# Will this change to a Trainium2 kernel pass its check?

The kernel runs 3 model parts in a row (bertb, ebf, cerebras) on the 8 cores of one Trainium2 chip. It is written with Tile and Bass and kept as a source tree under src/, which a build step joins into one file. The check builds it, runs it in the instruction-level simulator with the race detector on, and compares the outputs with a reference. The source before the change passes.

## The change

~~~diff
--- a/src/common/exchange.py
+++ b/src/common/exchange.py
@@ -55,5 +55,5 @@
         if arm.logical % N_CORE == 0:
             for r in range(N_CORE):
                 k.nc.gpsimd.wait_ge(k.s.rx[f"probe{i}{r}"], engines(r))
-                k.nc.gpsimd.nop()
+                k.nc.gpsimd.nop().then_inc(k.s.first['probe_nop'], 1)
 
--- a/src/common/sems.py
+++ b/src/common/sems.py
@@ -15,7 +15,7 @@
     done: tuple
 ATT = ("sc", "mx", "nm", "rw", "rc", "st", "ex", "av", "mv")
 RX = ("mix0a", "mix0b", "mix0c", "key0", "key1", "val0", "val1", "hand", "seg2", "mix2a", "mix2b", "row2a", "row2b", "sum2a", "sum2b", "out0", "out1", "out2a", "out2b", "kv_free", "hand_free", "cer_free") + tuple(f"probe{i}{r}" for i in range(3) for r in range(8))
-FIRST = ("pid", "wk", "wq", "wv", "x0", "x1", "x2", "x3", "x4", "vec", "row", "rows0", "xpad", "own", "bcast", "bcast0", "pbpad", "row1", "row2", "vec2", "xs2", "ebf_bias0", "ebf_bias1", "probe_sent")
+FIRST = ("pid", "wk", "wq", "wv", "x0", "x1", "x2", "x3", "x4", "vec", "row", "rows0", "xpad", "own", "bcast", "bcast0", "pbpad", "row1", "row2", "vec2", "xs2", "ebf_bias0", "ebf_bias1", "probe_sent", "probe_nop")
 def alloc(tc):
     new = tc.alloc_semaphore
     return Sems(
--- a/src/schedule.py
+++ b/src/schedule.py
@@ -51,6 +51,8 @@
 def bertb(k, pid):
     nc, s, t = k.nc, k.s, k.t
     n = consts.emit(nc, s, Counts(), k.arena, t)
+    nc.gpsimd.wait_ge(s.dve, 4)
+    exchange.probe(k, 0)
     early = [u for u in k.u.values() if not u.after]
     stream.load(nc, s, early[:6])
     load.rows_sync(k)
@@ -62,13 +64,15 @@
     ebf_load.position_bias(k)
     n = project.frames(k, n)
     n = project.emit(k, n)
+    k.nc.gpsimd.wait_ge(s.pe, bertb_plan.PE_ATTEND)
+    exchange.probe(k, 1)
     n = project.half_of_b(k, n)
     n = attend_order.emit(k, n)
     n = ffn.pads(k, n)
     n = mix.send_segs(k, n)
     n = mix.send_rest(k, n)
     padded = n.pool
-    exchange.probe(k, 0)
+    exchange.probe(k, 2)
     n = ffn.zero_rows(k, n)
     load.late_sync(k)
     ebf_load.rows(k, n.pool)
@@ -129,7 +133,6 @@
     exchange.close(k, n, k.s.done[0])
     return n
 def cerebras(k, n, pid):
-    exchange.probe(k, 1)
     n = cer_load.masks(k, n)
     cer_load.residual(k, pid)
     n = cer_project.emit(k, n)
@@ -137,7 +140,6 @@
     n = cer_out.emit(k, n)
     n = cer_mlp.emit(k, n)
     exchange.collect(k, "out1", ebf_output.SENDS, k.s.done[1], k.dram["y1"])
-    exchange.probe(k, 2)
     for i in range(2):
         n = cer_mlp.total(k, n, i)
         cer_output.send(k, n, i)
~~~

## Review

The diff moves three exchange.probe calls and adds a then_inc on probe_nop. From the first hunk: how does probe send, which semaphores does it increment and wait on, and which memory does it read and write?

~~~text
$ cat -n src/common/exchange.py | sed -n '1,75p'
1	from concourse import replica_groups as groups
2	N_CORE = 8
3	ARRIVED = 16
4	def scatter(k, out, in_, sem, pattern):
5	    k.nc.gpsimd.remote_dma_broadcast_einops(out, in_, remote_sem=k.s.rx[sem], local_sem=k.s.tx, rearrange=pattern)
6	def gather(k, out, in_, sem, pattern, **sizes):
7	    k.nc.gpsimd.remote_dma_broadcast_einops(out, in_, remote_sem=k.s.rx[sem], local_sem=k.s.tx, repeat=pattern, sizes=sizes or None)
8	def grant(k, sem, pe=0, dve=0):
9	    if pe:
10	        k.nc.gpsimd.wait_ge(k.s.pe, pe)
11	    if dve:
12	        k.nc.gpsimd.wait_ge(k.s.dve, dve)
13	    k.nc.gpsimd.remote_sem_update_broadcast(remote_sem=k.s.rx[sem], local_sem=k.s.granted)
14	def granted(k, sem):
15	    k.nc.gpsimd.wait_ge(k.s.rx[sem], ARRIVED)
16	def arms(k):
17	    for arm in k.nc.gpsimd.switch_core_id(n=128):
18	        rank = arm.logical % N_CORE
19	        phys = groups.logical_to_physical_core_id(arm.logical - rank)
20	        to = type(arm.pa).from_phys(phys)
21	        mask = groups.get_dma_mask_from_physical(arm.pa.phys, phys)
22	        def send(out, in_, sem):
23	            k.nc.gpsimd.remote_dma(
24	                out_ap=out, in_ap=in_, remote_sem=k.s.rx[sem], local_sem=k.s.sent, pid=to.pnc, routing_id=to.rid, dma_engine_mask=mask
25	            )
26	        yield rank, send
27	def collect(k, sem, count, done, buffer):
28	    k.nc.gpsimd.clobber_nop([k.nc.gpsimd.lower_ap(buffer[:])])
29	    for arm in k.nc.gpsimd.switch_core_id(n=128):
30	        if arm.logical % N_CORE == 0:
31	            k.nc.gpsimd.wait_ge(k.s.rx[sem], count * sum(engines(r) for r in range(N_CORE)))
32	    k.nc.gpsimd.nop().then_inc(done, 1)
33	def close(k, n, done):
34	    for sem, count in ((k.s.pe, n.pe), (k.s.act, n.act), (k.s.dve, n.dve)):
35	        k.nc.gpsimd.wait_ge(sem, count)
36	    k.nc.gpsimd.nop().then_inc(done, 1)
37	def leave(k, broadcasts, sends):
38	    for arm in k.nc.gpsimd.switch_core_id(n=128):
39	        k.nc.gpsimd.wait_ge(k.s.sent, engines(arm.logical % N_CORE) * sends)
40	    k.nc.gpsimd.wait_ge(k.s.tx, ARRIVED * broadcasts)
41	    k.nc.gpsimd.wait_ge(k.s.granted, ARRIVED * 3)
42	def engines(rank):
43	    return 16 if rank < 4 else 8
44	def probe(k, i):
45	    for arm in k.nc.gpsimd.switch_core_id(n=128):
46	        rank = arm.logical % N_CORE
47	        phys = groups.logical_to_physical_core_id(arm.logical - rank)
48	        to = type(arm.pa).from_phys(phys)
49	        mask = groups.get_dma_mask_from_physical(arm.pa.phys, phys)
50	        k.nc.gpsimd.remote_dma(
51	            out_ap=k.t["par"][rank : rank + 1, 5 + i : 6 + i], in_ap=k.t["par"][0:1, 4:5], remote_sem=k.s.rx[f"probe{i}{rank}"], local_sem=k.s.first["probe_sent"], pid=to.pnc, routing_id=to.rid, dma_engine_mask=mask
52	        )
53	        k.nc.gpsimd.wait_ge(k.s.first["probe_sent"], engines(rank) * (i + 1))
54	    for arm in k.nc.gpsimd.switch_core_id(n=128):
55	        if arm.logical % N_CORE == 0:
56	            for r in range(N_CORE):
57	                k.nc.gpsimd.wait_ge(k.s.rx[f"probe{i}{r}"], engines(r))
58	                k.nc.gpsimd.nop()
~~~

Lines 50-58 of src/common/exchange.py answer: probe i sends par[0:1, 4:5] to row rank, column 5+i of par, signals probe_sent and a per-rank probe semaphore, waits on the first, and on core 0 waits on the second. Following par from there: which lines write or read par, and which others use the probe names?

~~~text
$ grep -rnE '\bpar\b|probe|"par"' src
src/ebf/norm_in.py:9:    norm.stats(nc, s, n.dve, n.pool, halves(x), t["stat"], LOC, 16, EPS, t["par"], shift=False)
src/ebf/hand.py:13:    norm.stats(nc, s, n.dve, n.pool, halves(x), t["stat"], m, 0, EPS, t["par"], shift=False)
src/ebf/mlp.py:11:    norm.stats(nc, s, n.dve, n.pool, x, t["stat"], OWN, 0, EPS, t["par"], shift=False)
src/ebf/merge.py:41:        nc.vector.tensor_scalar(t["pairT"][:, :, edge], t["pairT"][:, :, edge], t["par"][:, side : side + 1], None, ALU.mult).then_inc(s.dve, 1)
src/ebf/gate.py:52:    nc.gpsimd.tensor_tensor(t["var_g"][:, 1:2], t["var_g"][:, 0:1], t["par"][0:LOC, 4:5], ALU.pow).then_inc(s.pool, 1)
src/ebf/gate.py:75:        nc.vector.tensor_scalar(t["uT"][:, :, edge], t["uT"][:, :, edge], t["par"][:, side : side + 1], None, ALU.mult).then_inc(s.dve, 1)
src/schedule.py:71:    exchange.probe(k, 0)
src/schedule.py:132:    exchange.probe(k, 1)
src/schedule.py:140:    exchange.probe(k, 2)
src/common/norm.py:4:def stats(nc, s, dve, pool, x, stat, m, base, eps, par, shift=True):
src/common/norm.py:10:    rstd(nc, s, dve + 3, pool, stat, m, base, eps, par)
src/common/norm.py:13:def rstd(nc, s, dve, pool, stat, m, base, eps, par):
src/common/norm.py:18:    nc.gpsimd.tensor_tensor(col(RSTD), col(VAR), par[0:m, 4:5], ALU.pow).then_inc(s.pool, 1)
src/common/consts.py:13:            ("par", [128, 8], F32, 3840),
src/common/consts.py:26:    nc.vector.memset(t["par"][:, 4:5], -0.5).then_inc(s.dve, 1)
src/common/consts.py:34:    par, row, bit = t["par"], t["id_row"], t["bit"]
src/common/consts.py:44:    nc.vector.tensor_copy(par[:, 0:1], index[:, 1:2]).then_inc(s.dve, 1)
src/common/consts.py:45:    nc.vector.tensor_scalar(par[:, 1:2], index[:, 1:2], -1.0, 1.0, ALU.mult, ALU.add).then_inc(s.dve, 1)
src/common/consts.py:46:    nc.vector.tensor_scalar(par[:, 2:3], index[:, 0:1], 0.5, None, ALU.is_gt).then_inc(s.dve, 1)
src/common/consts.py:47:    nc.vector.tensor_scalar(par[:, 3:4], index[:, 0:1], 6.5, None, ALU.is_lt).then_inc(s.dve, 1)
src/common/exchange.py:44:def probe(k, i):
src/common/exchange.py:51:            out_ap=k.t["par"][rank : rank + 1, 5 + i : 6 + i], in_ap=k.t["par"][0:1, 4:5], remote_sem=k.s.rx[f"probe{i}{rank}"], local_sem=k.s.first["probe_sent"], pid=to.pnc, routing_id=to.rid, dma_engine_mask=mask
src/common/exchange.py:53:        k.nc.gpsimd.wait_ge(k.s.first["probe_sent"], engines(rank) * (i + 1))
src/common/exchange.py:57:                k.nc.gpsimd.wait_ge(k.s.rx[f"probe{i}{r}"], engines(r))
src/common/sems.py:17:RX = ("mix0a", "mix0b", "mix0c", "key0", "key1", "val0", "val1", "hand", "seg2", "mix2a", "mix2b", "row2a", "row2b", "sum2a", "sum2b", "out0", "out1", "out2a", "out2b", "kv_free", "hand_free", "cer_free") + tuple(f"probe{i}{r}" for i in range(3) for r in range(8))
src/common/sems.py:18:FIRST = ("pid", "wk", "wq", "wv", "x0", "x1", "x2", "x3", "x4", "vec", "row", "rows0", "xpad", "own", "bcast", "bcast0", "pbpad", "row1", "row2", "vec2", "xs2", "ebf_bias0", "ebf_bias1", "probe_sent")
src/cerebras/mlp.py:21:    norm.rstd(nc, s, dve + 1, pool, stat, 128, base, EPS, t["par"])
src/cerebras/project.py:32:    nc.vector.tensor_scalar(t["qb2"][:], t["qb_raw"][:, 0:128], t["par"][:, 1:2], None, ALU.mult).then_inc(s.dve, 1)
src/cerebras/project.py:34:    nc.vector.scalar_tensor_tensor(t["qb2"][:], t["qb_raw"][:, 128:256], t["par"][:, 0:1], t["qb2"][:], ALU.mult, ALU.add).then_inc(s.dve, 1)
src/cerebras/plan.py:14:FROM_BEFORE = ("ident", "ones", "vec", "par", "stat", "hand_all", "rows2", "bqk2")
src/cerebras/load.py:24:    nc, s, mask, par = k.nc, k.s, k.t["mask"], k.t["par"]
src/cerebras/load.py:32:    nc.vector.tensor_scalar(mask[:, 2, :], mask[:, 0, :], par[:, 1:2], None, ALU.mult).then_inc(s.dve, 1)
src/cerebras/load.py:34:    nc.vector.scalar_tensor_tensor(mask[:, 2, :], mask[:, 1, :], par[:, 0:1], mask[:, 2, :], ALU.mult, ALU.add).then_inc(s.dve, 1)
src/bertb/project.py:50:    mask = k.t["par"][0:rows, 0:1].bitcast(U32).unsqueeze(1).broadcast_to([rows, i, 64])
src/bertb/project.py:111:    nc, s, par = k.nc, k.s, k.t["par"]
src/bertb/project.py:120:        keep = par[0:64, 1 - half : 2 - half]
src/bertb/attend.py:92:        nc.vector.tensor_scalar(t["kept"][:, half, 0:nq], rinv, t["par"][0:64, 1 - half : 2 - half], None, ALU.mult).then_inc(s.dve, 1)
src/bertb/norms.py:14:    norm.rstd(nc, s, n.dve + 3, n.pool, stat, 64, 0, EPS, k.t["par"])
src/bertb/norms.py:27:    norm.stats(nc, s, n.dve, n.pool, x1, t["stat"], 120, 16, EPS, t["par"], shift=False)
src/bertb/norms.py:59:    norm.stats(nc, s, n.dve, n.pool, ps, t["stat"], 120, 16, EPS, t["par"], shift=False)
~~~

The grep shows the -0.5 memset of par column 4 at src/common/consts.py line 26 and par at offset 3840. From those lines: which place in the dve count does that memset hold, against the new wait_ge(s.dve, 4), and does emit also write columns 5 to 7?

~~~text
$ cat -n src/common/consts.py | sed -n '1,75p'
1	from concourse import bass
2	from src.common import arena as A
3	from src.common.types import ALU, BF16, F32, U32
4	def tensors(arena):
5	    return A.table(
6	        arena, A.CONST, A.DIAG,
7	        [
8	            ("ident", [128, 128], BF16, 0),
9	            ("flip", [128, 128], BF16, 256),
10	            ("ones", [128, 512], BF16, 512),
11	            ("vec", [128, 384], F32, 1536),
12	            ("vec_rows", [128, 3, 128], BF16, 3072),
13	            ("par", [128, 8], F32, 3840),
14	            ("pid", [128, 1], U32, 3872),
15	            ("id_row", [128, 2], BF16, 3904),
16	            ("bit", [128, 1], U32, 3936),
17	            ("stat", [128, 32], F32, 3968),
18	        ],
19	    )
20	def load_id(nc, s, t):
21	    nc.sync.dma_start(out=t["pid"][0:1], in_=bass.AP(nc.partition_id_tensor, 0, [[1, 1], [1, 1]])).then_inc(s.first["pid"], 16)
22	def emit(nc, s, n, arena, t):
23	    nc.vector.memset(t["rows0"][:], 0.0).then_inc(s.dve, 1)
24	    nc.vector.memset(t["vec_rows"][:], 0.0).then_inc(s.dve, 1)
25	    nc.vector.memset(t["ones"][:], 1.0).then_inc(s.dve, 1)
26	    nc.vector.memset(t["par"][:, 4:5], -0.5).then_inc(s.dve, 1)
27	    nc.gpsimd.memset(t["ident"][:], 0.0).then_inc(s.pool, 1)
28	    nc.gpsimd.memset(t["flip"][:], 0.0).then_inc(s.pool, 1)
29	    nc.gpsimd.wait_ge(s.pool, n.pool + 2)
30	    for name, base, step, width in (("ident", 0, -1, 128), ("flip", -119, 1, 128)):
31	        nc.gpsimd.affine_select(
32	            out=t[name][:], in_=t[name][:], compare_op=ALU.not_equal, fill=1.0, base=base, pattern=[[step, width]], channel_multiplier=1
33	        ).then_inc(s.pool, 1)
34	    par, row, bit = t["par"], t["id_row"], t["bit"]
35	    nc.vector.wait_ge(s.first["pid"], 16)
36	    nc.vector.tensor_copy(row[0:1, 0:1], t["pid"][0:1]).then_inc(s.dve, 1)
37	    nc.vector.tensor_scalar(bit[0:1], t["pid"][0:1], 1, None, ALU.bitwise_and).then_inc(s.dve, 1)
38	    nc.vector.wait_ge(s.dve, n.dve + 6)
39	    nc.vector.tensor_copy(row[0:1, 1:2], bit[0:1]).then_inc(s.dve, 1)
40	    nc.tensor.wait_ge(s.dve, n.dve + 7)
41	    index = arena.bank(7, 128, 2)
42	    nc.tensor.matmul(index, t["ones"][0:1, 0:128], row[0:1, :], start=True, stop=True).then_inc(s.pe, 1)
43	    nc.vector.wait_ge(s.pe, n.pe + 1)
44	    nc.vector.tensor_copy(par[:, 0:1], index[:, 1:2]).then_inc(s.dve, 1)
45	    nc.vector.tensor_scalar(par[:, 1:2], index[:, 1:2], -1.0, 1.0, ALU.mult, ALU.add).then_inc(s.dve, 1)
46	    nc.vector.tensor_scalar(par[:, 2:3], index[:, 0:1], 0.5, None, ALU.is_gt).then_inc(s.dve, 1)
47	    nc.vector.tensor_scalar(par[:, 3:4], index[:, 0:1], 6.5, None, ALU.is_lt).then_inc(s.dve, 1)
48	    return n._replace(pe=n.pe + 1, pool=n.pool + 4, dve=n.dve + 11)
~~~

The first hunk of src/schedule.py places probe 0 after consts.emit, and the second places probe 1 behind a wait on bertb_plan.PE_ATTEND. What stands ahead of and behind these places in bertb, and in which order are the later stages emitted?

~~~text
$ cat -n src/schedule.py | sed -n '1,80p'
1	from contextlib import ExitStack
2	from src.bertb import attend_order, ffn, load, mix, norms, output, project
3	from src.bertb import plan as bertb_plan
4	from src.cerebras import attend as cer_attend
5	from src.cerebras import fold
6	from src.cerebras import load as cer_load
7	from src.cerebras import mlp as cer_mlp
8	from src.cerebras import out as cer_out
9	from src.cerebras import output as cer_output
10	from src.cerebras import plan as cer_plan
11	from src.cerebras import project as cer_project
12	from src.common import arena as A
13	from src.common import consts, exchange, sems, stream, vec
14	from src.common.kernel import Kernel
15	from src.common.types import BF16, Counts
16	from src.ebf import attend as ebf_attend
17	from src.ebf import gate, hand, merge, mlp, norm_in, taps
18	from src.ebf import load as ebf_load
19	from src.ebf import output as ebf_output
20	from src.ebf import plan as ebf_plan
21	from src.ebf import project as ebf_project
22	def run(tc, ins, outs):
23	    nc = tc.nc
24	    with ExitStack() as stack:
25	        arena = A.Arena(nc, stack)
26	        t = consts.tensors(arena) | bertb_plan.tensors(arena) | ebf_plan.tensors(arena)
27	        early, late = t | cer_plan.early(arena), cer_plan.tensors(arena)
28	        t = early | late
29	        shapes = {"y0": [1280, 768], "y1": [768, 768], "y1_all": [256, 768], "xpad": [264, 768], "pbpad": [12, ebf_plan.PB]}
30	        dram = {name: nc.dram_tensor(f"{name}_rows", shape, BF16) for name, shape in shapes.items()}
31	        k = Kernel(nc, sems.alloc(tc), t, {}, arena, ins, dram)
32	        d0, d1 = k.s.done
33	        first = [x[:] for x in early.values()] + [arena.psum[:]] + [dram[x][:] for x in ("y1", "y1_all", "xpad", "pbpad")]
34	        with tc.tile_critical(name="bertb_ebf", done={(d0, 1): [dram["y0"][:]], (d0, 2): first}):
35	            first_loads(k)
36	            pid = nc.sync.partition_id()
37	            k.u.update(stream.place(arena, bertb_plan.units(ins) + ebf_plan.units(ins, dram["pbpad"], pid) + cer_plan.units(ins, pid)))
38	            first += [u.tensor[:] for u in k.u.values()]
39	            n = bertb(k, pid)
40	            n = ebf(k, n, pid)
41	        store(nc, tc, pid, [(outs[0][:, :], dram["y0"][:, :])])
42	        last = [x[:] for name, x in late.items() if name != "y2_all0"] + [t[name][:] for name in cer_plan.FROM_BEFORE]
43	        last += [u.tensor[:] for u in k.u.values() if u.name.startswith("cerebras")] + [arena.psum[:], dram["y1_all"][:]]
44	        with tc.tile_critical(name="cerebras", done={(d1, 1): [dram["y1"][:]], (d1, 2): [t["y2_all0"][:]], (d1, 3): last}):
45	            cerebras(k, n, pid)
46	        pairs = [(outs[2][128 * i : 128 * i + 128, :], t[f"y2_all{i}"][:]) for i in range(2)]
47	        store(nc, tc, pid, [(outs[1][:, :], dram["y1"][:, :])] + pairs)
48	def first_loads(k):
49	    consts.load_id(k.nc, k.s, k.t)
50	    load.first(k)
51	def bertb(k, pid):
52	    nc, s, t = k.nc, k.s, k.t
53	    n = consts.emit(nc, s, Counts(), k.arena, t)
54	    early = [u for u in k.u.values() if not u.after]
55	    stream.load(nc, s, early[:6])
56	    load.rows_sync(k)
57	    load.own_sync(k, pid)
58	    vec.load(nc, s, k.ins, t["vec_rows"])
59	    cer_load.columns(k, pid)
60	    load.own_last(k, pid)
61	    stream.load(nc, s, early[6:])
62	    ebf_load.position_bias(k)
63	    n = project.frames(k, n)
64	    n = project.emit(k, n)
65	    n = project.half_of_b(k, n)
66	    n = attend_order.emit(k, n)
67	    n = ffn.pads(k, n)
68	    n = mix.send_segs(k, n)
69	    n = mix.send_rest(k, n)
70	    padded = n.pool
71	    exchange.probe(k, 0)
72	    n = ffn.zero_rows(k, n)
73	    load.late_sync(k)
74	    ebf_load.rows(k, n.pool)
75	    ffn.residual(k)
76	    n = vec.transpose(nc, s, n, k.arena, t["vec_rows"], t["ident"], t["vec"], 4)
77	    n = ffn.project(k, n, padded)
78	    stream.load(nc, s, [u for u in k.u.values() if 0 < u.after <= ebf_plan.PE_PROJECT])
79	    projected = n.pe
80	    n = norms.norm_a(k, n)
~~~

Line 26 is the fourth dve increment in emit, columns 5 to 7 stay unwritten there, and bertb runs project.frames, project.emit, half_of_b, then attend_order.emit. Open hazards: a wait at PE_ATTEND that the tensor engine reaches only with later gpsimd work, a dve count reached by other increments, a semaphore clear or limit, probe arrival at core 0 before it starts, and changed queue order. What is PE_ATTEND?

~~~text
$ grep -rnE 'PE_ATTEND|PE_[A-Z]+ *=|s\.first\b|\.clear|sem_clear|barrier' src
src/ebf/project.py:43:        nc.tensor.wait_ge(s.first["row1"], 48)
src/ebf/plan.py:7:PE_NORM = before.PE_END
src/ebf/plan.py:8:PE_KEYS = PE_NORM + 2
src/ebf/plan.py:9:PE_GATE = PE_KEYS + 8
src/ebf/plan.py:10:PE_QUERIES = PE_GATE + 26
src/ebf/plan.py:11:PE_SCALE = PE_QUERIES + 6
src/ebf/plan.py:12:PE_ATTEND = PE_SCALE + 1
src/ebf/plan.py:13:PE_PROJECT = PE_ATTEND + 6
src/ebf/plan.py:14:PE_MERGE = PE_PROJECT + 9
src/ebf/plan.py:16:PE_UP = PE_NORM_M + 3
src/ebf/plan.py:17:PE_DOWN = PE_UP + 12
src/ebf/plan.py:18:PE_HAND = PE_DOWN + 1
src/ebf/plan.py:19:PE_END = PE_HAND + 2
src/ebf/plan.py:70:        return Unit(f"ebf_bias{b}", [LOC, 6, D], parts[0:2], PE_ATTEND + 2 + 4 * b, parts[2])
src/ebf/load.py:6:        nc.sync.dma_start(out=pad[:, lo:hi], in_=pb[:, src : src + hi - lo]).then_inc(s.first["pbpad"], 16)
src/ebf/load.py:7:    nc.sync.wait_ge(s.first["pbpad"], 48)
src/ebf/load.py:12:        nc.sync.dma_start(out=k.t["rows1"][0:1, col : col + 768], in_=bass.AP(k.ins[name], 0, [[768, 1], [1, 768]])).then_inc(s.first["row1"], 16)
src/common/stream.py:37:            nc.sync.dma_start(out=p.tensor[p.third[0]], in_=p.third[1]).then_inc(s.first[p.name], 16)
src/common/stream.py:41:        engine.wait_ge(s.first[p.name], 16)
src/common/consts.py:21:    nc.sync.dma_start(out=t["pid"][0:1], in_=bass.AP(nc.partition_id_tensor, 0, [[1, 1], [1, 1]])).then_inc(s.first["pid"], 16)
src/common/consts.py:35:    nc.vector.wait_ge(s.first["pid"], 16)
src/common/exchange.py:51:            out_ap=k.t["par"][rank : rank + 1, 5 + i : 6 + i], in_ap=k.t["par"][0:1, 4:5], remote_sem=k.s.rx[f"probe{i}{rank}"], local_sem=k.s.first["probe_sent"], pid=to.pnc, routing_id=to.rid, dma_engine_mask=mask
src/common/exchange.py:53:        k.nc.gpsimd.wait_ge(k.s.first["probe_sent"], engines(rank) * (i + 1))
src/common/vec.py:24:                s.first["vec"], 16
src/common/vec.py:27:    nc.tensor.wait_ge(s.first["vec"], 16 * N_DMA)
src/common/vec.py:28:    nc.tensor.wait_ge(s.first["vec2"], 64)
src/cerebras/plan.py:7:PE_PROJECT = before.PE_END
src/cerebras/plan.py:8:PE_ATTEND = PE_PROJECT + 6
src/cerebras/plan.py:9:PE_OUT = PE_ATTEND + 9
src/cerebras/plan.py:10:PE_NORM = PE_OUT + 2
src/cerebras/plan.py:11:PE_SUM = PE_NORM + 24
src/cerebras/plan.py:12:PE_END = PE_SUM + 2
src/cerebras/fold.py:30:    nc.vector.wait_ge(s.first["row2"], 64)
src/cerebras/load.py:11:            k.nc.sync.dma_start(out=row, in_=k.ins[name][bass.ds(first, 128)].unsqueeze(0)).then_inc(k.s.first["vec2"], 16)
src/cerebras/load.py:20:        nc.sync.dma_start(out=t[0:1, B_V + 128 * i : B_V + 128 * i + 128], in_=ins["cerebras_b_v"][bass.ds(first, 128)].unsqueeze(0)).then_inc(k.s.first["row2"], 16)
src/cerebras/load.py:22:        nc.sync.dma_start(out=t[0:1, col : col + COLS], in_=ins[name][:].unsqueeze(0)).then_inc(k.s.first["row2"], 16)
src/cerebras/load.py:39:    k.nc.sync.dma_start(out=k.t["xs2"][:], in_=rows).then_inc(k.s.first["xs2"], 16)
src/cerebras/out.py:10:    nc.tensor.wait_ge(s.first["xs2"], 16)
src/bertb/project.py:3:from src.bertb.plan import B_KQV, PE_ATTEND
src/bertb/project.py:45:    assert y.n.pe == PE_ATTEND
(59 lines in all)
~~~

The value in src/bertb/plan.py was cut off, but src/bertb/project.py line 45 asserts a count equal to PE_ATTEND. Followed from there: does that count fall at the end of project.emit, and does any gpsimd instruction have to issue after the new wait for the tensor engine to reach it?

~~~text
$ cat -n src/bertb/project.py | sed -n '1,80p'
1	from concourse import bass
2	from src.bertb.config import HALF, HEAD, SEG0, T
3	from src.bertb.plan import B_KQV, PE_ATTEND
4	from src.common import tables
5	from src.common.mm import accumulate, warm
6	from src.common.tally import Tally
7	from src.common.types import ACT, ALU, U32
8	CHUNKS = ((0, 512), (512, 512), (1024, 256))
9	ON_ACT = (1, 3, 5, 7)
10	def frames(k, n):
11	    nc, s, t = k.nc, k.s, k.t
12	    nc.gpsimd.wait_ge(s.pool, n.pool)
13	    for name in ("qa", "ka", "kb", "qb"):
14	        nc.gpsimd.memset(t[name][64:128, :], 0.0).then_inc(s.pool, 1)
15	    nc.gpsimd.wait_ge(s.pool, n.pool + 4)
16	    for head in range(2):
17	        nc.gpsimd.memset(t["vab"][:, :, head, HEAD:], 1.0).then_inc(s.pool, 1)
18	    nc.gpsimd.wait_ge(s.pool, n.pool + 6)
19	    for name in ("ka", "kb"):
20	        nc.gpsimd.memset(t[name][64:65, :], 1.0).then_inc(s.pool, 1)
21	    return n._replace(pool=n.pool + 8)
22	def emit(k, n):
23	    y = Tally(k, n)
24	    tables.load(k, tables.LOG_EXP)
25	    k.nc.tensor.wait_ge(k.s.pool, 4)
26	    warm(k, 6, 5)
27	    tiles = {}
28	    for i in range(4):
29	        tile(k, y, tiles, i)
30	    heads = {"row": select(k, y, k.t["rows0"][0:1, B_KQV : B_KQV + 576].rearrange("p (i c) -> p i c", i=3), ("row", 48))}
31	    heads["k"] = select(k, y, k.t["wkqv"][:, 0], ("wk", 32))
32	    columns = biases(k, y, heads["row"])
33	    heads["q"] = select(k, y, k.t["wkqv"][:, 1], ("wq", 32))
34	    for engine in (k.nc.scalar, k.nc.vector):
35	        y.wait(engine, columns)
36	    chunk(k, y, tiles, 0, 0, heads["k"])
37	    chunk(k, y, tiles, 0, 1, heads["q"])
38	    for i in range(4, 10):
39	        tile(k, y, tiles, i)
40	    chunk(k, y, tiles, 1, 0)
41	    select(k, y, k.t["wkqv"][:, 2], ("wv", 32))
42	    chunk(k, y, tiles, 1, 1)
43	    chunk(k, y, tiles, 2, 0)
44	    chunk(k, y, tiles, 2, 1)
45	    assert y.n.pe == PE_ATTEND
46	    return y.n
47	def select(k, y, w, arrived):
48	    rows, i, _ = w.shape
49	    k.nc.vector.wait_ge(k.s.first[arrived[0]], arrived[1])
50	    mask = k.t["par"][0:rows, 0:1].bitcast(U32).unsqueeze(1).broadcast_to([rows, i, 64])
51	    y.wait(k.nc.vector, ("dve", y.n.dve))
52	    return y.up("dve", k.nc.vector.copy_predicated(w[:, :, 0:64], mask, w[:, :, 128:192]))
53	def biases(k, y, row):
54	    nc, t = k.nc, k.t
55	    y.wait(nc.tensor, row)
56	    for j in range(2):
57	        op = nc.tensor.matmul(
58	            k.arena.bank(7, 128, 1, j), t["rows0"][:, B_KQV + 192 * j : B_KQV + 192 * j + 128], t["ones"][:, 0:1], start=True, stop=True
59	        )
60	    y.wait(nc.vector, y.up("pe", op))
61	    y.up("dve", nc.vector.tensor_copy(t["bkq"][:, 0:2], k.arena.bank(7, 128, 2)))
62	    return y.up("dve", nc.vector.tensor_scalar(t["bkq"][:, 2:3], k.arena.bank(7, 128, 1, 1), 0.125, None, ALU.mult))
63	def tile(k, y, tiles, i):
64	    nc, t = k.nc, k.t
65	    bank = i % 4
66	    nc.tensor.wait_ge(k.s.first[f"x{i // 2}"], 16)
67	    if i >= 4:
68	        y.wait(nc.tensor, tiles[i - 4])
69	    for c in range(6):
70	        op = nc.tensor.transpose(k.arena.bank16(bank, 128, 128, 128 * c), t["xs"][:, i, 128 * c : 128 * c + 128], t["ident"][:])
71	    there = y.up("pe", op)
72	    src = k.arena.bank16(bank, 128, 768).rearrange("p (c q) -> p c q", c=6)
73	    dst = t["xT"][:, :, 128 * i : 128 * i + 128]
74	    if i in ON_ACT:
75	        y.wait(nc.scalar, there)
76	        tiles[i] = y.up("act", nc.scalar.copy(dst, src))
77	    else:
78	        y.wait(nc.vector, there)
79	        tiles[i] = y.up("dve", nc.vector.tensor_copy(dst, src))
80	def chunk(k, y, tiles, c, j, weights=None):
~~~

The diff touches FIRST in src/common/sems.py. From that hunk: how are the FIRST and RX names turned into semaphores, are any of them cleared, and does another name alias one of them?

~~~text
$ cat -n src/common/sems.py | sed -n '1,50p'
1	from typing import NamedTuple
2	N_LOAD = 8
3	class Sems(NamedTuple):
4	    pe: object
5	    act: object
6	    dve: object
7	    pool: object
8	    load: tuple
9	    first: dict
10	    att: dict
11	    rx: dict
12	    tx: object
13	    sent: object
14	    granted: object
15	    done: tuple
16	ATT = ("sc", "mx", "nm", "rw", "rc", "st", "ex", "av", "mv")
17	RX = ("mix0a", "mix0b", "mix0c", "key0", "key1", "val0", "val1", "hand", "seg2", "mix2a", "mix2b", "row2a", "row2b", "sum2a", "sum2b", "out0", "out1", "out2a", "out2b", "kv_free", "hand_free", "cer_free") + tuple(f"probe{i}{r}" for i in range(3) for r in range(8))
18	FIRST = ("pid", "wk", "wq", "wv", "x0", "x1", "x2", "x3", "x4", "vec", "row", "rows0", "xpad", "own", "bcast", "bcast0", "pbpad", "row1", "row2", "vec2", "xs2", "ebf_bias0", "ebf_bias1", "probe_sent")
19	def alloc(tc):
20	    new = tc.alloc_semaphore
21	    return Sems(
22	        pe=new("pe"),
23	        act=new("act"),
24	        dve=new("dve"),
25	        pool=new("pool"),
26	        load=tuple(new(f"load{i}") for i in range(N_LOAD)),
27	        first={k: new(f"first_{k}") for k in FIRST},
28	        att={k: new(f"att_{k}") for k in ATT},
29	        rx={k: new(f"rx_{k}") for k in RX},
30	        tx=new("tx"),
31	        sent=new("sent"),
32	        granted=new("granted"),
33	        done=(new("done0"), new("done1")),
34	    )
~~~

Project lines 22-46 put nothing on gpsimd directly, and lines 16-34 of sems.py give each name its own semaphore with no clear printed; the tails of chunk and half_of_b remain unread. From arena CONST and DIAG at consts.py line 6: who else in common places memory in CONST, and who issues on gpsimd there?

~~~text
$ grep -rnE 'CONST|DIAG|gpsimd\.(wait_ge|dma|remote|iota|nop|clobber)|exchange\.(scatter|gather|grant|granted|arms|collect|close|leave)|PE_ATTEND =|def up|getattr' src/common
src/common/norm.py:15:    nc.gpsimd.wait_ge(s.dve, dve)
src/common/norm.py:17:    nc.gpsimd.wait_ge(s.pool, pool + 1)
src/common/norm.py:21:    nc.gpsimd.wait_ge(s.pool, pool)
src/common/arena.py:5:CONST = BASE + N_SLOT * SLOT
src/common/arena.py:6:CONST_BYTES = 4096
src/common/arena.py:7:DIAG = CONST + CONST_BYTES
src/common/arena.py:8:DIAG_BYTES = 30720
src/common/arena.py:9:WORK = DIAG + DIAG_BYTES
src/common/tally.py:4:    def up(self, name, op):
src/common/tally.py:5:        self.n = self.n._replace(**{name: getattr(self.n, name) + 1})
src/common/tally.py:6:        op.then_inc(getattr(self.s, name), 1)
src/common/tally.py:7:        return name, getattr(self.n, name)
src/common/tally.py:13:            engine.wait_ge(getattr(self.s, name), count)
src/common/tally.py:15:        return getattr(self.s, mark[0]), mark[1]
src/common/consts.py:6:        arena, A.CONST, A.DIAG,
src/common/consts.py:29:    nc.gpsimd.wait_ge(s.pool, n.pool + 2)
src/common/exchange.py:5:    k.nc.gpsimd.remote_dma_broadcast_einops(out, in_, remote_sem=k.s.rx[sem], local_sem=k.s.tx, rearrange=pattern)
src/common/exchange.py:7:    k.nc.gpsimd.remote_dma_broadcast_einops(out, in_, remote_sem=k.s.rx[sem], local_sem=k.s.tx, repeat=pattern, sizes=sizes or None)
src/common/exchange.py:10:        k.nc.gpsimd.wait_ge(k.s.pe, pe)
src/common/exchange.py:12:        k.nc.gpsimd.wait_ge(k.s.dve, dve)
src/common/exchange.py:13:    k.nc.gpsimd.remote_sem_update_broadcast(remote_sem=k.s.rx[sem], local_sem=k.s.granted)
src/common/exchange.py:15:    k.nc.gpsimd.wait_ge(k.s.rx[sem], ARRIVED)
src/common/exchange.py:23:            k.nc.gpsimd.remote_dma(
src/common/exchange.py:28:    k.nc.gpsimd.clobber_nop([k.nc.gpsimd.lower_ap(buffer[:])])
src/common/exchange.py:31:            k.nc.gpsimd.wait_ge(k.s.rx[sem], count * sum(engines(r) for r in range(N_CORE)))
src/common/exchange.py:32:    k.nc.gpsimd.nop().then_inc(done, 1)
src/common/exchange.py:35:        k.nc.gpsimd.wait_ge(sem, count)
src/common/exchange.py:36:    k.nc.gpsimd.nop().then_inc(done, 1)
src/common/exchange.py:39:        k.nc.gpsimd.wait_ge(k.s.sent, engines(arm.logical % N_CORE) * sends)
src/common/exchange.py:40:    k.nc.gpsimd.wait_ge(k.s.tx, ARRIVED * broadcasts)
src/common/exchange.py:41:    k.nc.gpsimd.wait_ge(k.s.granted, ARRIVED * 3)
src/common/exchange.py:50:        k.nc.gpsimd.remote_dma(
src/common/exchange.py:53:        k.nc.gpsimd.wait_ge(k.s.first["probe_sent"], engines(rank) * (i + 1))
src/common/exchange.py:57:                k.nc.gpsimd.wait_ge(k.s.rx[f"probe{i}{r}"], engines(r))
src/common/exchange.py:58:                k.nc.gpsimd.nop()
~~~

The addition of probe_nop raises the count of allocated semaphores, and it is incremented but never awaited in the diff. From sems.py line 20, alloc_semaphore: where does the library allocate, limit, clear or release such semaphores?

~~~text
$ grep -rnE 'alloc_semaphore|clear_sem|sem_clear|semaphore.*(clear|limit|leak|exhaust|never)|class .*(Semaphore|Race)|update_broadcast\(|def nop' lib/concourse
(library or docs, not printed)
~~~

The common grep shows one CONST table between CONST and DIAG, and gpsimd issuing the remote transfers of exchange.py; callers in bertb stay unread. The library grep pointed to lib/concourse/tile_rust.pyi line 734 for alloc_semaphore. When are those semaphores cleared, and does a kernel-entry barrier protect the early remote increments of probe 0?

~~~text
$ cat -n lib/concourse/tile_rust.pyi | sed -n '725,765p'
(library or docs, not printed)
~~~

From bertb in schedule.py, where probes 0 and 1 now stand before half_of_b and mix.send_segs: which bertb lines issue or wait on gpsimd, grant or receive from other cores, and what is PE_ATTEND in src/bertb/plan.py?

~~~text
$ grep -rnE 'gpsimd|exchange|scatter|gather|grant|PE_[A-Z]+ =|\("pool"|"dve", 1|s\.dve, 1\)' src/bertb
src/bertb/mix.py:3:from src.common import exchange
src/bertb/mix.py:6:    nc.gpsimd.wait_ge(s.att["mv"], 2)
src/bertb/mix.py:7:    nc.gpsimd.wait_ge(s.pool, n.pool)
src/bertb/mix.py:9:    nc.gpsimd.tensor_copy(t["send"][0:64, :, 64:].rearrange("p r (g q) -> p g r q", g=3), segs).then_inc(s.pool, 1)
src/bertb/mix.py:10:    nc.gpsimd.wait_ge(s.att["mv"], 3)
src/bertb/mix.py:11:    nc.gpsimd.wait_ge(s.pool, n.pool + 1)
src/bertb/mix.py:12:    scatter(k, slice(0, 128), slice(64, LOC), "mix0a")
src/bertb/mix.py:16:    nc.gpsimd.wait_ge(s.att["mv"], 4)
src/bertb/mix.py:17:    nc.gpsimd.tensor_copy(t["send"][0:64, :, 0:64], t["mixa"][:, 0:SEG0].rearrange("p (r q) -> p r q", r=8)).then_inc(s.pool, 1)
src/bertb/mix.py:18:    nc.gpsimd.wait_ge(s.pool, n.pool + 1)
src/bertb/mix.py:19:    scatter(k, slice(0, 64), slice(0, 64), "mix0b")
src/bertb/mix.py:20:    nc.gpsimd.wait_ge(s.att["mv"], 5)
src/bertb/mix.py:21:    scatter(k, slice(64, 128), slice(0, 64), "mix0c")
src/bertb/mix.py:23:def scatter(k, rows, cols, sem):
src/bertb/mix.py:24:    exchange.scatter(k, k.t["recv"][rows, :, cols], k.t["send"][rows, :, cols], sem, "R p S f -> S p R f")
src/bertb/output.py:1:from src.common import exchange
src/bertb/output.py:4:    k.nc.gpsimd.wait_ge(k.s.dve, n.dve)
src/bertb/output.py:6:    for rank, to_rank0 in exchange.arms(k):
src/bertb/project.py:12:    nc.gpsimd.wait_ge(s.pool, n.pool)
src/bertb/project.py:14:        nc.gpsimd.memset(t[name][64:128, :], 0.0).then_inc(s.pool, 1)
src/bertb/project.py:15:    nc.gpsimd.wait_ge(s.pool, n.pool + 4)
src/bertb/project.py:17:        nc.gpsimd.memset(t["vab"][:, :, head, HEAD:], 1.0).then_inc(s.pool, 1)
src/bertb/project.py:18:    nc.gpsimd.wait_ge(s.pool, n.pool + 6)
src/bertb/project.py:20:        nc.gpsimd.memset(t[name][64:65, :], 1.0).then_inc(s.pool, 1)
src/bertb/project.py:112:    nc.gpsimd.wait_ge(s.pool, n.pool)
src/bertb/project.py:113:    nc.gpsimd.memset(k.t["qbn"][:, T:], 0.0).then_inc(s.pool, 1)
src/bertb/project.py:114:    nc.gpsimd.wait_ge(s.act, n.act)
src/bertb/project.py:115:    nc.gpsimd.wait_ge(s.pe, PE_ATTEND)
src/bertb/project.py:116:    nc.gpsimd.wait_ge(s.pool, n.pool + 1)
src/bertb/project.py:122:        nc.gpsimd.tensor_scalar(first, tokens[:, :, 32 * half : 32 * half + 32], keep, None, ALU.mult).then_inc(s.pool, 1)
src/bertb/project.py:124:        nc.gpsimd.tensor_scalar(segs, windows(k.t["qbn"], SEG0 - 4 + 20 * half, 20), keep, None, ALU.mult).then_inc(s.pool, 1)
src/bertb/project.py:125:    nc.gpsimd.wait_ge(s.pool, n.pool + 5)
src/bertb/project.py:126:    nc.gpsimd.tensor_tensor(halves[0], halves[0], halves[1], ALU.add).then_inc(s.pool, 1)
src/bertb/plan.py:45:PE_PROJECT, PE_ATTEND, PE_VEC, PE_OUT, PE_NORM, PE_UP, PE_DOWN, PE_END = 1, 18, 21, 24, 26, 30, 54, 59
src/bertb/ffn.py:14:    k.nc.gpsimd.wait_ge(k.s.pe, PE_VEC)
src/bertb/ffn.py:16:        k.nc.gpsimd.memset(k.t[name][:, :, LOC:], 0.0).then_inc(k.s.pool, 1)
src/bertb/ffn.py:19:    k.nc.gpsimd.memset(k.t["rows1"][:], 0.0).then_inc(k.s.pool, 1)
src/bertb/attend.py:92:        nc.vector.tensor_scalar(t["kept"][:, half, 0:nq], rinv, t["par"][0:64, 1 - half : 2 - half], None, ALU.mult).then_inc(s.dve, 1)
src/bertb/load.py:7:    k.nc.sync.wait_ge(k.s.dve, 1)
src/bertb/norms.py:8:    nc.vector.bn_stats(out=stat[:, 0:6], in_=ps).then_inc(s.dve, 1)
(47 lines in all)
~~~

The stub says that an id from alloc_semaphore is cleared and freed as the context closes, or before that if free_semaphores is called on it within a critical section; with fresh=True the id is one outside the context's poison set, never cleared while the context was open, meant for a semaphore that other cores increment, where this core has no means to place their first increments after that clear. The lines read show no entry barrier. PE_ATTEND is 18, and project.py lines 112-126 show half_of_b waiting on it too. From the added id: does the library show how many semaphore ids remain?

~~~text
$ grep -rnE '(NUM|MAX|N)_[A-Z_]*SEM[A-Z_]*|num_semaphores|[Nn]o (free|more) semaphore|semaphores? (left|in use)|out of semaphores' lib/concourse/bass.py
(library or docs, not printed)
~~~

The last grep showed an imported constant NUM_HW_SEMAPHORES at bass.py line 65 but not how many ids remain, so that hazard stays open. The probe counts close on printed lines. The question left to the check: does any early ordering or resource limit still fail?

## Verdict

1. The change moves probe 0 behind consts.emit, probe 1 behind project.emit and probe 2 to the old place of probe 0, and increments a new semaphore on the nop.
2. Source read: probe reads par[0:1, 4:5]. consts.py lines 23-26 make its memset the fourth dve increment, and the new wait is for 4. Lines 44-47 write columns 0 to 3; probes write columns 5 to 7. In first_loads (schedule.py lines 48-50), consts.load_id increments only first["pid"]; the body of load.first was not read, so an earlier dve increment there is unlikely but open.
3. Local counts: probes still run as 0, 1, 2, so engines(rank) * (i + 1) at exchange.py line 53 fits, and each rank and probe has its own receiving semaphore.
4. Blocking: plan.py line 45 sets PE_ATTEND to 18, and project.py line 45 asserts that count at the end of emit. The bertb grep shows gpsimd work in project.py at lines 12-20, before the wait, and from 112 on, after it. Each other core sends probes 0 and 1 on local waits, so core 0 likely does not block.
5. probe_nop: sems.py lines 19-27 allocate it separately; the diff adds no wait on it. The number of free ids is open, one more likely fits.
6. Entry: the first remote increment now comes earlier, and no entry barrier was read. The ordering against a clear is open, but old mix0a likely relied on the same.
The weightiest risk is step 2 and likely comes out safe.

Forecast: passes.

## The check

~~~text
tile_stack_bertb_ebf_cerebras.py: 49 modules, 2215 lines
Relative error of output 0 in the simulator: 3.541e-03
Relative error of output 1 in the simulator: 5.658e-03
Relative error of output 2 in the simulator: 6.468e-03
1 passed
~~~

## What the pass rests on

The check passed with three outputs within tolerance, so the hazards left open did not fire. Safety likely rests most on the new wait for dve 4 before probe 0. Does taking only that wait away leave the read of par[0:1, 4:5] unordered after its memset?

The wait_ge(s.dve, 4) on gpsimd orders the read of par[0:1, 4:5] by probe 0 in exchange.py line 51 after the vector memset in consts.py line 26, the fourth dve increment. The one gpsimd wait inside consts.emit is on s.pool, raised there by gpsimd itself, so it gives no order with the vector engine. Without the wait, the remote transfer and the memset touch the same four bytes with nothing between them, and the kernel should fail with a data race, or with a read of unwritten bytes if the transfer comes first.

~~~diff
--- a/src/schedule.py
+++ b/src/schedule.py
@@ -51,7 +51,6 @@
 def bertb(k, pid):
     nc, s, t = k.nc, k.s, k.t
     n = consts.emit(nc, s, Counts(), k.arena, t)
-    nc.gpsimd.wait_ge(s.dve, 4)
     exchange.probe(k, 0)
     early = [u for u in k.u.values() if not u.after]
     stream.load(nc, s, early[:6])
~~~

Likely a data race from the race detector, a RaceCondition between the memset of par column 4 on the vector engine and the remote transfer of probe 0 on gpsimd that reads it.

~~~text
tile_stack_bertb_ebf_cerebras.py: 49 modules, 2214 lines
E   concourse.bass_interp.WorkerRaceCondition: Worker process crashed during simulation: 1 (exit code 1), 2 (exit code 1), 3 (exit code 1), 4 (exit code 1), 5 (exit code 1), 6 (exit code 1), 7 (exit code 1), 8 (exit code 1)
E   Worker 1 raised bass_rust.RaceCondition: Single-core race (core 0)
E   READ(timed_kernel/par_99) without proper synchronization with prior op WRITE(timed_kernel/par_99) which is DVE instruction #4, but this READ is only synchronized with DVE instructions through #0. The current op is SDMA packets on hostgen queue block 1 (after this core's REBASE #1) engines 0,1,2,3,4,5,6,7,8,9,10,11,12,13,14,15 (#0 on engine 0).
E   Prior Instruction I-256 : DVE Memset out=[dt.float32@timed_kernel/par_99_set+4:[[8, 128], [1, 1]]] mode=Const constant=3204448256  update:S[dve]++1 layer=timed_kernel
E   Current Instruction I-292 :  PL RemoteDMAHostgenTriggerAnt out=[dt.float32@timed_kernel/par_99_set+5:[[8, 1], [1, 1]]] in=[dt.float32@timed_kernel/par_99_set+4:[[8, 1], [1, 1]]] local_sem_update=SyncUpdate(sync_type='semaphore', id=136, ant_name='first_probe_sent', update_mode='sem-add-imm', update_value=16, update_reg=None) dma_engine_masks=[65535] alu_ops=[0] n_srcs=[1] n_dsts=[1] dst_core_ids=[4] dst_routing_ids=[0] dst_write_sems=[169] dst_write_sem_names=['rx_probe00'] src_core_ids=[256] src_read_sems=[256] src_read_sem_names=['']  layer=timed_kernel
E   Prior WRITE AP: PhysicalAccessPattern(ap=[[8, 128], [1, 1]], offset=4, dtype=dt.float32, dynamic_ap_info=None, memref='timed_kernel/par_99', memsetref='timed_kernel/par_99_set', shape_register=None, bass_ap=None)
E   Current READ AP: PhysicalAccessPattern(ap=[[8, 1], [1, 1]], offset=4, dtype=dt.float32, dynamic_ap_info=None, memref='timed_kernel/par_99', memsetref='timed_kernel/par_99_set', shape_register=None, bass_ap=None)
E   Shadow view of prior WRITE:13
E   Shadow view of current READ:37
E   Prior Instruction Traceback:
E     File "test_sim_stack_bertb_ebf_cerebras.py", line 1161, in test_tile_stack_bertb_ebf_cerebras
E       _rtest()
E     File "test_sim_stack_bertb_ebf_cerebras.py", line 867, in test_tile_stack_bertb_ebf_cerebras
E       _ret = tile_stack_bertb_ebf_cerebras_kernel(tc, ins, outs)
E     File "src/main.py:15, in tile_stack_bertb_ebf_cerebras_kernel
E       schedule__run(tc, ins, outs)
E     File "src/schedule.py:39, in schedule__run
E       n = schedule__bertb(k, pid)
E     File "src/schedule.py:53, in schedule__bertb
E       n = common_consts__emit(nc, s, common_types__Counts(), k.arena, t)
E     File "src/common/consts.py:26, in common_consts__emit
E       nc.vector.memset(t["par"][:, 4:5], -0.5).then_inc(s.dve, 1)
E   Current Instruction Traceback:
E     File "test_sim_stack_bertb_ebf_cerebras.py", line 1161, in test_tile_stack_bertb_ebf_cerebras
E       _rtest()
E     File "test_sim_stack_bertb_ebf_cerebras.py", line 867, in test_tile_stack_bertb_ebf_cerebras
E       _ret = tile_stack_bertb_ebf_cerebras_kernel(tc, ins, outs)
E     File "src/main.py:15, in tile_stack_bertb_ebf_cerebras_kernel
E       schedule__run(tc, ins, outs)
E     File "src/schedule.py:39, in schedule__run
E       n = schedule__bertb(k, pid)
E     File "src/schedule.py:54, in schedule__bertb
E       common_exchange__probe(k, 0)
E     File "src/common/exchange.py:50, in common_exchange__probe
E       k.nc.gpsimd.remote_dma(
E   caused by RuntimeError: in instruction I-292: OpDebugInfo(OpDebugInfoData { op_name: None, tensorizer_id: None, filename: Some("tile_stack_bertb_ebf_cerebras.py"), lineno: Some(784), bass_funcname: Some("common_exchange__probe"), kernel_name: Some("test_tile_stack_bertb_ebf_cerebras:timed_kernel"), 
E   (The other workers' errors are in this exception's `raised`, and on stderr.)
1 failed
~~~

## Why

In src/schedule.py the new gpsimd wait_ge(s.dve, 4) stands between consts.emit and probe 0, whose remote transfer in src/common/exchange.py reads par[0:1, 4:5]. The memset of that column, src/common/consts.py line 26, is the fourth dve increment in emit, and the race message calls it DVE instruction #4. With that wait alone removed, the run ended in a RaceCondition on core 0: the read was synchronized with DVE instructions only through #0. The runs do not isolate the wait on PE_ATTEND, the places of probes 1 and 2, the entry order of remote increments, or probe_nop. To carry away: probe 0's transfer failed right after consts.emit with no gpsimd wait on dve between, and the check passed with the wait for 4 there, and also with probe 0 after mix.send_rest, as in the earlier source.

Read before the verdict: src/common/exchange.py:1-75, src/common/consts.py:1-75, src/schedule.py:1-80, src/bertb/project.py:1-80, src/common/sems.py:1-50, lib/concourse/tile_rust.pyi:725-765.
